# Will this change to a Trainium2 kernel pass its check?

The kernel runs 3 model parts in a row (bitnet, griffin, tinyllama) on the 8 cores of one Trainium2 chip. It is written with Tile and Bass and kept as a source tree under src/, which a build step joins into one file. The check builds it, runs it in the instruction-level simulator with the race detector on, and compares the outputs with a reference. The source before the change passes.

## The change

~~~diff
--- a/src/bitnet/attention.py
+++ b/src/bitnet/attention.py
@@ -45,8 +45,11 @@
         nmx, total, inv = (sm[:, j, 5 * self.c + self.i : 5 * self.c + self.i + 1] for j in range(3))
         nc.vector.reduce_max(nmx, s, axis=self.k.X, negate=True)
         nc.scalar.activation(self.p, s, ACT.Exp, bias=nmx, accum_out=total)
-        nc.vector.reciprocal(inv, total)
-        nc.gpsimd.tensor_scalar_mul(self.p, self.p, inv)
+        self.sums = total, inv
+    def normalize(self):
+        total, inv = self.sums
+        self.k.nc.vector.reciprocal(inv, total)
+        self.k.nc.gpsimd.tensor_scalar_mul(self.p, self.p, inv)
     def turn(self):
         nc, a = self.k.nc, self.k.arena
         ps = a.bank("tp", (OWN, 4, OWN), BF16)
@@ -75,6 +78,8 @@
         if step < len(tiles):
             tiles[step].scores()
             tiles[step].softmax()
+        if 0 <= step - 1 < len(tiles):
+            tiles[step - 1].normalize()
         if 0 <= step - LAG_TURN < len(tiles):
             tiles[step - LAG_TURN].turn()
         if 0 <= step - LAG_MIX:
@@ -82,7 +87,7 @@
             tiles[done].mix()
             if done % 5 == 4:
                 c = done // 5
-                landed.append(k.landing.data(c, 8 * MIX))
+                landed.append(k.landing.data(f"b_mix{c}", 8 * MIX))
                 by_core = landed[c].rearrange("p (r n) -> p r n", r=8)
                 k.exchange.gather((by_core, k.arena[f"b_mix{c}"][:], "R p n -> S p R n"))
     return landed
--- a/src/bitnet/mlp.py
+++ b/src/bitnet/mlp.py
@@ -1,6 +1,6 @@
 from src.bitnet.config import D, EPS, FFC, FFR, KC, MAIN, OWN, REM0, TC
 from src.common.layout import chunks, in_blocks, in_runs, own_columns
-from src.common.mm import ACT, chain, side_by_side
+from src.common.mm import ACT, chain
 from src.common.norms import rstd_from_sums
 from src.common.sums import added, partial
 def load(k):
@@ -11,10 +11,15 @@
         k.stream.load(a["b_wgu"][:, 16:, j, :], in_blocks(w[REM0:, :]), packet=2 * FFC)
 def load_down(k):
     a, w = k.arena, k.ins["bitnet_w_down"]
-    k.nc.gpsimd.memset(a["b_wdr"][:32, :], 0.0)
+    k.nc.gpsimd.memset(a["b_wdr"][:], 0.0)
     for m in range(3):
         k.stream.load(a["b_wd"][:, m, :], w[m * 128 : (m + 1) * 128, :])
     k.stream.load(a["b_wdr"][16:64, :], w[384:FFC, :])
+def pair_up(k):
+    for j in range(2):
+        k.nc.gpsimd.tensor_copy(k.arena["b_wgur"][:, :, j, :], k.arena["b_wgu"][:, :, j, FFC - 64 :])
+    for c in range(2):
+        k.nc.gpsimd.memset(k.arena[f"b_hidr{c}"][64:, :], 0.0)
 def scales(k, c, sums):
     nc, a = k.nc, k.arena
     ps = a.bank("misc", (128, 512))
@@ -34,7 +39,7 @@
     nc.vector.tensor_mul(r3, r3, rs)
 def gated(k, dst, c, turn, gate, up, n):
     nc, a = k.nc, k.arena
-    relu, act = (a["b_gated"][:n, turn % 3, j, :] for j in range(2))
+    relu, act = (a["b_gated"][:n, turn % 2, j, :] for j in range(2))
     nc.scalar.activation(relu, gate, ACT.Relu)
     nc.vector.tensor_mul(act, relu, up)
     nc.vector.tensor_mul(relu, relu, a[f"b_r3{c}"][:n, 1, :])
@@ -46,24 +51,22 @@
     def group(m):
         gate, up = (a.bank("acc", (128, TC)) for _ in range(2))
         for j, ps in enumerate((gate, up)):
-            chain(nc, ps[:], ((w[:, i, j, m * 128 : (m + 1) * 128], rhs[i]) for i in range(KC)))
+            last = chain(nc, ps[:], ((w[:, i, j, m * 128 : (m + 1) * 128], rhs[i]) for i in range(KC)))
         if m == 0:
             scales(k, c, sums)
+            k.stream.hold(last)
         gated(k, a[f"b_hid{c}"][:, m, :], c, m, gate[:], up[:], 128)
     def last():
         ps = a.bank("acc", (128, TC))
-        side_by_side(
-            nc,
-            [ps[64 * j : 64 * j + 64, :] for j in range(2)],
-            [[(w[:, i, j, FFC - 64 : FFC], rhs[i]) for j in range(2)] for i in range(KC)],
-        )
+        pairs = a["b_wgur"][:].rearrange("p i j n -> p i (j n)")
+        chain(nc, ps[:], ((pairs[:, i, :], rhs[i]) for i in range(KC)))
         up = a["b_gated"][64:128, 0, 1, :]
         nc.scalar.copy(up, ps[64:128, :])
         relu, act = a["b_gated"][:64, 0, 0, :], a["b_gated"][:64, 1, 0, :]
         nc.scalar.activation(relu, ps[:64, :], ACT.Relu)
         nc.vector.tensor_mul(act, relu, up)
         nc.vector.tensor_mul(relu, relu, a[f"b_r3{c}"][:64, 1, :])
-        nc.vector.tensor_mul(a[f"b_hidr{c}"][:], act, relu)
+        nc.vector.tensor_mul(a[f"b_hidr{c}"][:64], act, relu)
     return [lambda m=m: group(m) for m in range(3)] + [last]
 def down(k, c):
     a = k.arena
@@ -72,10 +75,10 @@
         return [(w[:, m, cols], hid[:, m, :]) for m in range(3)] + [(wr[:, cols], hidr[:])]
     main = lambda g: terms(slice(g // 2 * MAIN + g % 2, g // 2 * MAIN + MAIN, 2))
     rest = lambda g: terms(slice(REM0 + g * 128, REM0 + (g + 1) * 128))
-    part, partr = a[f"b_part{c}"], a[f"b_partr{c}"]
+    part, partr = a["b_part"], a["b_partr"]
     partial(k, part[:], 16, main)
     partial(k, partr[:], 4, rest)
-    landed = k.landing.data(c, 16 * TC + 8 * OWN)
+    landed = k.landing.data(f"b_sum{c}", 16 * TC + 8 * OWN)
     by_core = lambda ap: ap.rearrange("p (s n) -> p s n", s=8)
     k.exchange.scatter(
         (by_core(landed[:, : 16 * TC]), by_core(part[:]), "R p S n -> S p R n"),
@@ -84,8 +87,8 @@
     return landed
 def finish(k, c, landed):
     nc, a = k.nc, k.arena
-    ps = added(k, landed[:, : 16 * TC], 2)
-    nc.vector.tensor_add(a[f"b_y{c}"][:], ps[:].rearrange("p (m t) -> p m t", m=2), a[f"b_x1{c}"][:])
-    ps = added(k, landed[:, 16 * TC :], 1)
-    nc.vector.tensor_add(a[f"b_yr{c}"][:], ps[:], a[f"b_x1r{c}"][:])
+    rest = added(k, landed[:, 16 * TC :], 1)
+    main = added(k, landed[:, : 16 * TC], 2)
+    nc.vector.tensor_add(a[f"b_y{c}"][:], main[:].rearrange("p (m t) -> p m t", m=2), a[f"b_x1{c}"][:])
+    nc.vector.tensor_add(a[f"b_yr{c}"][:], rest[:], a[f"b_x1r{c}"][:])
 
--- a/src/bitnet/plan.py
+++ b/src/bitnet/plan.py
@@ -34,14 +34,17 @@
         Buf("b_xrr", (128, 2 * OWN), BF16, B_QKV, B_WO),
         Buf("b_wgu", (128, KC, 2, FFC), BF16, B_QKV, B_MLP),
         Buf("b_wd", (128, 3, D), BF16, B_QKV, B_MLP),
-        Buf("b_wdr", (64, D), BF16, B_QKV, B_MLP),
-        Buf("b_gated", (128, 3, 2, TC), F32, B_MLP, B_MLP),
+        Buf("b_wdr", (128, D), BF16, B_QKV, B_MLP),
+        Buf("b_wgur", (128, KC, 2, 64), BF16, B_ATT, B_MLP),
+        Buf("b_gated", (128, 2, 2, TC), F32, B_MLP, B_MLP),
+        Buf("b_part", (128, 8 * 2 * TC), BF16, B_MLP, G_IN),
+        Buf("b_partr", (128, 8 * OWN), BF16, B_MLP, G_IN),
     ]
     for c in "01":
         out += [
             Buf("b_mix" + c, (128, MIX), BF16, B_ATT, B_MLP),
-            Buf("b_x1" + c, (128, 2, TC), F32, B_WO, B_DOWN),
-            Buf("b_x1r" + c, (128, OWN), F32, B_WO, B_DOWN),
+            Buf("b_x1" + c, (128, 2, TC), F32, B_WO, G_IN),
+            Buf("b_x1r" + c, (128, OWN), F32, B_WO, G_IN),
             Buf("b_sq" + c, (128, 2, TC), BF16, B_WO, B_MLP),
             Buf("b_sqr" + c, (128, OWN), BF16, B_WO, B_MLP),
             Buf("b_xg" + c, (128, 2, TC), BF16, B_WO, B_DOWN),
@@ -49,9 +52,7 @@
             Buf("b_st" + c, (1, TC + OWN), F32, B_WO, B_DOWN),
             Buf("b_r3" + c, (128, 2, TC), F32, B_MLP, B_MLP),
             Buf("b_hid" + c, (128, 3, TC), BF16, B_MLP, B_MLP),
-            Buf("b_hidr" + c, (64, TC), BF16, B_MLP, B_MLP),
-            Buf("b_part" + c, (128, 8 * 2 * TC), BF16, B_MLP, G_IN),
-            Buf("b_partr" + c, (128, 8 * OWN), BF16, B_MLP, G_IN),
+            Buf("b_hidr" + c, (128, TC), BF16, B_ATT, B_MLP),
             Buf("b_y" + c, (128, 2, TC), BF16, B_MLP, G_MLP),
             Buf("b_yr" + c, (128, OWN), BF16, B_MLP, G_IN),
             Buf("b_ytok" + c, (OWN, 2, MAIN), BF16, B_DOWN, G_GATE),
--- a/src/bitnet/proj.py
+++ b/src/bitnet/proj.py
@@ -35,7 +35,7 @@
     nc.vector.tensor_scalar_mul(a[f"b_xgr{c}"][:], x1r[:], k.rows.col("b_gmr"))
 def hand_out(k, c):
     nc, a = k.nc, k.arena
-    landed = k.landing.data(c, 16 * TC + 8 * OWN)
+    landed = k.landing.data(f"b_x1{c}", 16 * TC + 8 * OWN)
     k.exchange.gather(
         share(landed[:, : 16 * TC], a[f"b_xg{c}"][:]),
         (landed[:, 16 * TC :].rearrange("p (r t) -> p r t", r=8), a[f"b_xgr{c}"][:], "R p t -> S p R t"),
--- a/src/common/arena.py
+++ b/src/common/arena.py
@@ -44,10 +44,14 @@
         self.bufs = {b.name: b for b in bufs}
         assert len(self.bufs) == len(bufs), "two buffers share a name"
         self.offsets = place(bufs)
-        self.tiles = {}
+        self.tiles, self.stage = {}, 0
+    def enter(self, stage):
+        assert stage > self.stage
+        self.stage = stage
     def __getitem__(self, name):
+        b = self.bufs[name]
+        assert b.first <= self.stage <= b.last, f"{name}: stages {b.first} to {b.last}, used in {self.stage}"
         if name not in self.tiles:
-            b = self.bufs[name]
             self.tiles[name] = self.sbuf.tile(list(b.shape), b.dtype, name=name, offset=self.offsets[name])
         return self.tiles[name]
     def bank(self, tag, shape, dtype=mybir.dt.float32):
--- a/src/common/landing.py
+++ b/src/common/landing.py
@@ -2,22 +2,23 @@
 from src.common.consts import ALWAYS
 from src.common.cores import BF16, F32
 SLOT = 3200
-SLOTS = 3
 STATS = 240
+SLOTS = {
+    "b_mix0": "a0", "b_x10": "a1", "b_sum0": "a2", "g_x0": "a0", "g_u0": "a1", "g_ts0": "a2", "g_x10": "a0", "g_sum0": "a1",
+    "b_mix1": "b0", "b_x11": "b1", "b_sum1": "b0", "g_x1": "b1", "g_u1": "b0", "g_ts1": "a1", "g_x11": "b0", "g_sum1": "b1",
+    "t_x": "b0", "t_mix": "b1", "t_y": "b0",
+}
 def buffers():
-    out = [Buf(f"l_data{c}{s}", (128, SLOT), BF16, *ALWAYS) for c in range(2) for s in range(SLOTS)]
+    out = [Buf("l_" + s, (128, SLOT), BF16, *ALWAYS) for s in sorted(set(SLOTS.values()))]
     return out + [Buf(f"l_stat{c}{s}", (8, STATS), F32, *ALWAYS) for c in range(2) for s in range(2)]
 class Landing:
     def __init__(self, k):
         self.k, self.turn = k, {}
     def aps(self):
         return [self.k.arena[b.name][:] for b in buffers()]
-    def data(self, c, width):
-        return self._next("data", c, SLOTS)[:, :width]
+    def data(self, name, width):
+        return self.k.arena["l_" + SLOTS[name]][:, :width]
     def stats(self, c, width):
-        return self._next("stat", c, 2)[:, :width]
-    def _next(self, kind, c, slots):
-        turn = self.turn.get((kind, c), -1) + 1
-        self.turn[kind, c] = turn
-        return self.k.arena[f"l_{kind}{c}{turn % slots}"]
+        turn = self.turn[c] = self.turn.get(c, -1) + 1
+        return self.k.arena[f"l_stat{c}{turn % 2}"][:, :width]
 
--- a/src/common/mm.py
+++ b/src/common/mm.py
@@ -4,7 +4,8 @@
 def chain(nc, out, terms):
     terms = list(terms)
     for i, (lhsT, rhs) in enumerate(terms):
-        nc.tensor.matmul(out, lhsT=lhsT, rhs=rhs, start=i == 0, stop=i == len(terms) - 1)
+        last = nc.tensor.matmul(out, lhsT=lhsT, rhs=rhs, start=i == 0, stop=i == len(terms) - 1)
+    return last
 def side_by_side(nc, outs, steps):
     steps = list(steps)
     for i, terms in enumerate(steps):
--- a/src/common/norms.py
+++ b/src/common/norms.py
@@ -1,9 +1,15 @@
-from src.common.mm import ACT, ALU, chain
+from src.common.arena import Buf
+from src.common.consts import ALWAYS
+from src.common.cores import F32
+from src.common.mm import ALU, chain
+from src.common.rsqrt import rsqrt
+def buffers():
+    return [Buf("n_mean", (128, 160), F32, *ALWAYS), Buf("n_step", (128, 160), F32, *ALWAYS)]
 def rstd_from_sums(k, out, sums, width, eps):
-    nc = k.nc
-    nc.vector.tensor_scalar(out, sums, 1.0 / width, eps, op0=ALU.mult, op1=ALU.add)
-    nc.scalar.activation(out, out, ACT.Sqrt)
-    nc.vector.reciprocal(out, out)
+    p, n = out.shape
+    mean, step = (k.arena[b][:p, :n] for b in ("n_mean", "n_step"))
+    k.nc.vector.tensor_scalar(mean, sums, 1.0 / width, eps, op0=ALU.mult, op1=ALU.add)
+    rsqrt(k, out, mean, step)
 def own_sums(k, row, squares):
     nc = k.nc
     ps, at = k.arena.bank("misc", (1, 512)), 0
--- /dev/null
+++ b/src/common/rsqrt.py
@@ -0,0 +1,14 @@
+from concourse import mybir
+from src.common.mm import ALU
+GUESS = 0x5F3759DF
+STEPS = 4
+def rsqrt(k, y, x, t):
+    nc = k.nc
+    bits = lambda ap: ap.bitcast(mybir.dt.int32)
+    nc.vector.tensor_scalar(bits(t), bits(x), 1, None, op0=ALU.logical_shift_right)
+    nc.vector.tensor_scalar(bits(y), bits(t), -1, GUESS, op0=ALU.mult, op1=ALU.add)
+    for _ in range(STEPS):
+        nc.vector.scalar_tensor_tensor(t, y, -0.5, y, op0=ALU.mult, op1=ALU.mult)
+        nc.vector.tensor_mul(t, t, x)
+        nc.vector.scalar_tensor_tensor(y, t, 1.5, y, op0=ALU.add, op1=ALU.mult)
+
--- a/src/common/stream.py
+++ b/src/common/stream.py
@@ -1,9 +1,17 @@
+from concourse import mybir
+SYNC = mybir.DependencyInfo(mybir.DependencyClass.Sync, mybir.DependencyReason.DATA)
 PACKET = 512
 class Stream:
     def __init__(self, k):
-        self.k = k
+        self.k, self.gate = k, None
+    def hold(self, until):
+        self.gate = until
     def load(self, dst, src, packet=PACKET):
-        return self.k.nc.sync.dma_start(out=dst, in_=src, max_dma_last_dim=packet)
+        load = self.k.nc.sync.dma_start(out=dst, in_=src, max_dma_last_dim=packet)
+        if self.gate is not None:
+            self.k.tc.add_manual_dep(load.ins, self.gate.ins.name, SYNC, reason="loads wait for an exchange")
+            self.gate = None
+        return load
     def small(self, dst, src):
         return self.k.nc.gpsimd.dma_start(out=dst, in_=src)
     def store(self, out, tile):
--- a/src/griffin/gates.py
+++ b/src/griffin/gates.py
@@ -25,22 +25,23 @@
             nc.scalar.activation(
                 a[f"g_{name}{c}"][:, m, :], ps[:], ACT.Tanh, bias=h[:, bias + m : bias + m + 1], scale=0.5
             )
-    for m in range(2):
-        recur(k, c, m)
-    ts = k.landing.data(c, 16 * n)
+    recur(k, c)
+    ts = k.landing.data(f"g_ts{c}", 16 * n)
     k.exchange.gather(share(ts, a[f"g_ts{c}"][:]))
     return ts
-def recur(k, c, m):
+def recur(k, c):
     nc, a = k.nc, k.arena
-    keep, feed, root, trail, u = (a[f"g_{x}{c}"][:, m, :] for x in ("tr", "ti", "root", "trail", "uc"))
-    s = a["g_half"][:, m : m + 1]
-    nc.scalar.activation(keep, keep, ACT.Exp, bias=s, scale=s)
-    nc.vector.scalar_tensor_tensor(root, keep, -1.0, keep, op0=ALU.mult, op1=ALU.mult)
-    nc.vector.tensor_scalar(root, root, 0.25, 0.25, op0=ALU.mult, op1=ALU.add)
-    nc.scalar.activation(root, root, ACT.Sqrt)
-    nc.vector.scalar_tensor_tensor(feed, feed, 1.0, u, op0=ALU.add, op1=ALU.mult)
-    nc.vector.tensor_mul(feed, feed, root)
-    first = 0.0 if c == 0 else a[f"g_trail{c - 1}"][:, m, -1:]
-    nc.vector.tensor_tensor_scan(trail, keep, feed, first, op0=ALU.mult, op1=ALU.add)
-    nc.vector.tensor_mul(a[f"g_ts{c}"][:, m, :], trail, a[f"g_side{c}"][:, m, :])
+    keep, feed, root, trail, u = (a[f"g_{x}{c}"] for x in ("tr", "ti", "root", "trail", "uc"))
+    for m in range(2):
+        s = a["g_half"][:, m : m + 1]
+        nc.scalar.activation(keep[:, m, :], keep[:, m, :], ACT.Exp, bias=s, scale=s)
+    nc.vector.scalar_tensor_tensor(root[:], keep[:], -1.0, keep[:], op0=ALU.mult, op1=ALU.mult)
+    nc.vector.tensor_scalar(root[:], root[:], 0.25, 0.25, op0=ALU.mult, op1=ALU.add)
+    nc.scalar.activation(root[:], root[:], ACT.Sqrt)
+    nc.vector.scalar_tensor_tensor(feed[:], feed[:], 1.0, u[:], op0=ALU.add, op1=ALU.mult)
+    nc.vector.tensor_mul(feed[:], feed[:], root[:])
+    for m in range(2):
+        first = 0.0 if c == 0 else a[f"g_trail{c - 1}"][:, m, -1:]
+        nc.vector.tensor_tensor_scan(trail[:, m, :], keep[:, m, :], feed[:, m, :], first, op0=ALU.mult, op1=ALU.add)
+    nc.vector.tensor_mul(a[f"g_ts{c}"][:], trail[:], a[f"g_side{c}"][:])
 
--- a/src/griffin/handover.py
+++ b/src/griffin/handover.py
@@ -7,7 +7,7 @@
     y, xg, sq, st = (a[f"{x}{c}"] for x in ("b_y", "g_xg", "g_sq", "g_st"))
     for m in range(2):
         nc.vector.tensor_scalar_mul(xg[:, m, :], y[:, m, :n], k.rows.col("g_g_a", m))
-    landed = k.landing.data(c, 16 * n)
+    landed = k.landing.data(f"g_x{c}", 16 * n)
     k.exchange.gather(share(landed, xg[:]))
     nc.scalar.activation(sq[:], y[:, :, :n], ACT.Square)
     own_sums(k, st[:], [[sq[:, m, :] for m in range(2)]])
--- a/src/griffin/inputs.py
+++ b/src/griffin/inputs.py
@@ -23,7 +23,7 @@
         u = a["g_u"][:, m, TAPS - 1 + t0 : TAPS - 1 + t0 + n]
         nc.scalar.activation(u, tmp, ACT.Identity, bias=k.rows.col("g_b_u", m))
         convolve(k, c, m)
-    u = k.landing.data(c, 16 * n)
+    u = k.landing.data(f"g_u{c}", 16 * n)
     k.exchange.gather(share(u, a[f"g_ub{c}"][:]))
     return u
 def convolve(k, c, m):
--- a/src/griffin/mlp.py
+++ b/src/griffin/mlp.py
@@ -13,7 +13,7 @@
     nc, a, n = k.nc, k.arena, CHUNKS[c][1]
     w, x, rs = a["g_wgu"], chunks(landed, n), a[f"g_rs2{c}"]
     def group(m):
-        gate, up = (a["g_gated"][:, m % 3, j, :n] for j in range(2))
+        gate, up = (a["g_gated"][:, m % 2, j, :n] for j in range(2))
         for j, dst in enumerate((gate, up)):
             ps = a.bank("acc", (128, n))
             chain(nc, ps[:], ((w[:, i, j, m * 128 : (m + 1) * 128], x[i]) for i in range(KC)))
@@ -30,7 +30,7 @@
         cols = slice(g // 2 * MAIN + g % 2, g // 2 * MAIN + MAIN, 2)
         return [(w[:, m, cols], hid[:, m, :]) for m in range(FFC // 128)]
     partial(k, part[:], 16, terms)
-    landed = k.landing.data(c, 16 * n)
+    landed = k.landing.data(f"g_sum{c}", 16 * n)
     by_core = lambda ap: ap.rearrange("p (s n) -> p s n", s=8)
     k.exchange.scatter((by_core(landed), by_core(part[:]), "R p S n -> S p R n"))
     return landed
--- a/src/griffin/plan.py
+++ b/src/griffin/plan.py
@@ -5,14 +5,16 @@
 VECTORS = ("g_a", "b_y", "b_u", "rate", "b_r", "b_i", "b_o", "g_m")
 def buffers():
     out = [
-        Buf("g_wyu", (128, KC, 2, MAIN), BF16, B_WO, G_GATE),
-        Buf("g_wri", (128, KC, 2, MAIN), BF16, B_WO, G_WO),
-        Buf("g_wo", (128, KC, MAIN), BF16, B_WO, G_MLP),
-        Buf("g_wgu", (128, KC, 2, FFC), BF16, B_DOWN, G_DOWN),
+        Buf("g_wyu", (128, KC, 2, MAIN), BF16, B_MLP, G_GATE),
+        Buf("g_wri", (128, KC, 2, MAIN), BF16, B_MLP, G_WO),
+        Buf("g_wo", (128, KC, MAIN), BF16, B_MLP, G_MLP),
+        Buf("g_wgu", (128, KC, 2, FFC), BF16, B_MLP, G_DOWN),
         Buf("g_wd", (128, FFC // 128, D), BF16, B_DOWN, G_DOWN),
         Buf("g_u", (128, 2, TAPS - 1 + TOKENS), F32, B_DOWN, G_GATE),
-        Buf("g_half", (128, 8), F32, B_DOWN, G_WO),
-        Buf("g_gated", (128, 3, 2, CHUNKS[0][1]), F32, G_MLP, G_DOWN),
+        Buf("g_half", (128, 8), F32, B_WO, G_WO),
+        Buf("g_gated", (128, 2, 2, CHUNKS[0][1]), F32, G_MLP, G_DOWN),
+        Buf("g_part0", (128, 8 * 2 * CHUNKS[0][1]), BF16, G_MLP, T_QKV),
+        Buf("g_part1", (128, 8 * 2 * CHUNKS[1][1]), BF16, G_MLP, T_QKV),
     ]
     for c, (_, n) in enumerate(CHUNKS):
         c = str(c)
@@ -35,7 +37,6 @@
             Buf("g_x1" + c, (128, 2, n), F32, G_WO, G_DOWN),
             Buf("g_x1g" + c, (128, 2, n), BF16, G_WO, G_DOWN),
             Buf("g_hid" + c, (128, FFC // 128, n), BF16, G_MLP, G_DOWN),
-            Buf("g_part" + c, (128, 8 * 2 * n), BF16, G_MLP, T_QKV),
             Buf("g_y" + c, (128, 2, n), BF16, G_DOWN, T_WO),
             Buf("g_ytok" + c, (80, 2, MAIN), BF16, G_DOWN, T_WO),
         ]
--- a/src/griffin/proj.py
+++ b/src/griffin/proj.py
@@ -14,7 +14,7 @@
             x1[:, m, :], ps[:], col("g_b_o", m), a[f"b_y{c}"][:, m, :n], op0=ALU.add, op1=ALU.add
         )
         nc.scalar.activation(x1g[:, m, :], x1[:, m, :], ACT.Copy, scale=col("g_g_m", m))
-    landed = k.landing.data(c, 16 * n)
+    landed = k.landing.data(f"g_x1{c}", 16 * n)
     k.exchange.gather(share(landed, x1g[:]))
     sq, st = a[f"g_sq{c}"], a[f"g_st2{c}"]
     nc.scalar.activation(sq[:], x1[:], ACT.Square)
--- a/src/schedule.py
+++ b/src/schedule.py
@@ -7,7 +7,7 @@
 from src.bitnet import proj as b_proj
 from src.bitnet import qkv as b_qkv
 from src.bitnet import rotary as b_rot
-from src.common import consts, landing
+from src.common import consts, landing, norms, stages
 from src.common.cores import Cores
 from src.common.exchange import Exchange
 from src.common.rows import Rows
@@ -28,7 +28,7 @@
 ENGINE = mybir.EngineType
 ORDERED = {ENGINE.PE, ENGINE.Activation, ENGINE.DVE, ENGINE.Pool, ENGINE.SP}
 def buffers(rows):
-    own = consts.buffers() + rows.buffers() + landing.buffers()
+    own = consts.buffers() + rows.buffers() + landing.buffers() + norms.buffers()
     return own + b_plan.buffers() + g_plan.buffers() + t_plan.buffers()
 def vectors():
     rows = Rows()
@@ -65,43 +65,52 @@
     b_qkv.trade(k, kv)
     b_rot.query_tables(k)
     b_qkv.q(k)
+    k.arena.enter(stages.B_ATT)
     mixes = b_att.attention(k)
+    k.arena.enter(stages.B_WO)
     k.rows.turn(k)
     b_inputs.residual(k)
     return mixes
 def bitnet_mlp(k, mixes):
-    for load in (g_in.load, g_gates.load, g_proj.load, t_cache.load_keys):
-        load(k)
+    b_mlp.pair_up(k)
+    g_gates.constants(k)
     x1, y, out = [], {}, {}
     for c in range(2):
         b_proj.project(k, c, mixes[c])
         x1.append(b_proj.hand_out(k, c))
+    k.arena.enter(stages.B_MLP)
     def down(c):
         y[c] = b_mlp.down(k, c)
     def finish(c):
         b_mlp.finish(k, c, y[c])
         out[c] = g_hand.hand_over(k, c)
-    weave(b_mlp.gate_up(k, 0, *x1[0]), (4, [lambda: down(0)]))
+    def load():
+        for part in (g_in.load, g_gates.load, g_proj.load, g_mlp.load):
+            part(k)
+    weave(b_mlp.gate_up(k, 0, *x1[0]), (1, [load]), (4, [lambda: down(0)]))
     weave(b_mlp.gate_up(k, 1, *x1[1]), (2, [lambda: finish(0)]), (4, [lambda: down(1)]))
+    k.arena.enter(stages.B_DOWN)
     b_out.output(k, 0)
-    g_mlp.load(k)
+    t_cache.load_keys(k)
     g_mlp.load_down(k)
-    g_gates.constants(k)
+    t_cache.load_values(k)
     t_rot.matrices(k)
     t_rot.mask(k)
     return out, lambda: finish(1)
 def griffin(k, x, finish_bitnet):
     u, ts, x1, y = {}, {}, {}, {}
+    k.arena.enter(stages.G_IN)
     u[0] = g_in.u_branch(k, 0, *x[0])
     g_in.side_branch(k, 0, x[0][0])
     finish_bitnet()
     t_cache.turn_keys(k, 0, 32)
     b_out.output(k, 1)
+    k.arena.enter(stages.G_GATE)
     ts[0] = g_gates.gates(k, 0, u[0])
     u[1] = g_in.u_branch(k, 1, *x[1])
     g_in.side_branch(k, 1, x[1][0])
     t_cache.turn_keys(k, 32, 60)
-    t_cache.load_rest(k)
+    k.arena.enter(stages.G_WO)
     t_cache.load_weights(k)
     k.outputs.store(0)
     x1[0] = g_proj.project(k, 0, ts[0])
@@ -112,8 +121,10 @@
         g_mlp.finish(k, c, y[c])
     def down(c):
         y[c] = g_mlp.down(k, c)
+    k.arena.enter(stages.G_MLP)
     weave(g_mlp.gate_up(k, 0, *x1[0]), (2, [project]))
     weave(g_mlp.gate_up(k, 1, *x1[1]), (4, [lambda: down(1), lambda: down(0)]))
+    k.arena.enter(stages.G_DOWN)
     finish(1)
     out = t_qkv.hand_over(k)
     finish(0)
@@ -121,10 +132,14 @@
         g_out.output(k, c)
     return out
 def tinyllama(k, x, sums):
+    k.arena.enter(stages.T_QKV)
     t_qkv.project(k, x, sums)
     t_qkv.turn(k)
+    k.arena.enter(stages.T_ATT)
     banks, new = t_att.scores(k)
     t_att.maxima(k, banks, new)
     t_att.weights(k, banks, new)
-    t_out.output(k, t_att.mix(k))
+    mixes = t_att.mix(k)
+    k.arena.enter(stages.T_WO)
+    t_out.output(k, mixes)
 
--- a/src/tinyllama/attention.py
+++ b/src/tinyllama/attention.py
@@ -99,7 +99,7 @@
     for g in range(2):
         src = lambda ap: ap.rearrange("p n (h g) -> p h n g", g=2)[:, :, :, g]
         nc.vector.tensor_mul(a["t_mix"][64 * g : 64 * g + 64], src(odd[:]), src(rec[:]))
-    landed = k.landing.data(1, 8 * COLS // 2)
+    landed = k.landing.data("t_mix", 8 * COLS // 2)
     k.exchange.gather((landed.rearrange("p (r n) -> p r n", r=8), a["t_mix"][:].rearrange("p h n -> p (h n)"), "R p n -> S p R n"))
     return landed
 
--- a/src/tinyllama/cache.py
+++ b/src/tinyllama/cache.py
@@ -9,10 +9,10 @@
     k.stream.load(a["t_wq"][:], in_runs(k.ins["tinyllama_w_q"], KC))
     for j, name in enumerate(("k", "v")):
         k.stream.load(a["t_wkv"][:, :, 64 * j : 64 * j + 64], in_runs(k.ins["tinyllama_w_" + name], KC))
-def load_rest(k):
+    k.stream.load(a["t_wo"][:], in_blocks(k.ins["tinyllama_w_o"]))
+def load_values(k):
     a = k.arena
     k.stream.load(a["t_vc"][:], k.ins["tinyllama_v_past"].rearrange("n o (p c) e -> p (n o) c e", c=BLOCKS), packet=640)
-    k.stream.load(a["t_wo"][:], in_blocks(k.ins["tinyllama_w_o"]))
 def turn_keys(k, lo, hi):
     nc, a = k.nc, k.arena
     keys = a["t_kc"][:].rearrange("p n c e -> p (n c e)")
--- a/src/tinyllama/output.py
+++ b/src/tinyllama/output.py
@@ -21,7 +21,7 @@
         nc.tensor.transpose(ps[:, m * 128 : (m + 1) * 128], y[:, m, :], a["c_ident"][:])
     for m in range(2):
         nc.scalar.copy(own_columns(tok[:], m), ps[:, m * 128 : (m + 1) * 128])
-    every = k.landing.data(1, 8 * MAIN)[:SEQS]
+    every = k.landing.data("t_y", 8 * MAIN)[:SEQS]
     k.exchange.gather((every.rearrange("p (r f) -> p r f", r=8), tok[:], "R p f -> S p R f"))
     k.stream.store(k.outs[2][:, :], every)
 
--- a/src/tinyllama/plan.py
+++ b/src/tinyllama/plan.py
@@ -1,13 +1,13 @@
 from src.common.arena import Buf
 from src.common.cores import BF16, F32
-from src.common.stages import B_DOWN, B_WO, G_DOWN, G_GATE, G_IN, G_WO, T_ATT, T_QKV, T_WO
+from src.common.stages import B_DOWN, G_DOWN, G_GATE, G_IN, G_WO, T_ATT, T_QKV, T_WO
 from src.tinyllama.config import BLOCKS, COLS, DH, GROUPS, KC, MAIN, OWN, SEQS
 def buffers():
     return [
         Buf("t_wq", (128, KC, GROUPS * DH), BF16, G_WO, T_QKV),
         Buf("t_wkv", (128, KC, 2 * DH), BF16, G_WO, T_QKV),
-        Buf("t_kc", (128, OWN, BLOCKS, DH), BF16, B_WO, G_GATE),
-        Buf("t_vc", (128, OWN, BLOCKS, DH), BF16, G_WO, T_ATT),
+        Buf("t_kc", (128, OWN, BLOCKS, DH), BF16, B_DOWN, G_GATE),
+        Buf("t_vc", (128, OWN, BLOCKS, DH), BF16, B_DOWN, T_ATT),
         Buf("t_kT", (128, OWN * BLOCKS // 2, 128), BF16, G_IN, T_ATT),
         Buf("t_wo", (128, KC, MAIN), BF16, G_WO, T_WO),
         Buf("t_rot", (128, 2, 128), BF16, B_DOWN, T_QKV),
--- a/src/tinyllama/qkv.py
+++ b/src/tinyllama/qkv.py
@@ -11,7 +11,7 @@
     y, sq = a["g_y1"][:, :, at : at + SEQS], a["t_sq"]
     for m in range(2):
         nc.vector.tensor_scalar_mul(a["t_xg"][:, m, :], y[:, m, :], k.rows.col("t_g_a", m))
-    landed = k.landing.data(1, 16 * SEQS)
+    landed = k.landing.data("t_x", 16 * SEQS)
     k.exchange.gather(share(landed, a["t_xg"][:]))
     nc.scalar.activation(sq[:], y, ACT.Square)
     own_sums(k, a["t_st"][:], [[sq[:, m, :] for m in range(2)]])
~~~

## Review

The change moves landing buffers to a named slot table, adds stage checks to the arena, gives the two chunks of bitnet shared partial-sum tiles and adds a manual load dependency. Which files exist under src, so that the exchange, the stages and the tile users named in the change can be opened by their true paths?

~~~text
$ wc -l src/*
    1 src/NAME
   88 src/bitnet/attention.py
   19 src/bitnet/config.py
   71 src/bitnet/inputs.py
   90 src/bitnet/mlp.py
   14 src/bitnet/output.py
   67 src/bitnet/plan.py
   47 src/bitnet/proj.py
   48 src/bitnet/qkv.py
   34 src/bitnet/rotary.py
  206 src/build.py
   54 src/common/arena.py
   25 src/common/consts.py
   11 src/common/cores.py
   70 src/common/exchange.py
   22 src/common/landing.py
   11 src/common/layout.py
   18 src/common/mm.py
   23 src/common/norms.py
   30 src/common/outputs.py
   54 src/common/rows.py
    1 src/common/stages.py
   10 src/common/stream.py
   33 src/common/sums.py
   11 src/common/weave.py
   11 src/griffin/config.py
   45 src/griffin/gates.py
   14 src/griffin/handover.py
   44 src/griffin/inputs.py
   40 src/griffin/mlp.py
    6 src/griffin/output.py
   46 src/griffin/plan.py
   22 src/griffin/proj.py
   34 src/main.py
  129 src/schedule.py
  104 src/tinyllama/attention.py
   27 src/tinyllama/cache.py
   12 src/tinyllama/config.py
   26 src/tinyllama/output.py
   43 src/tinyllama/plan.py
   42 src/tinyllama/qkv.py
   33 src/tinyllama/rotary.py
 1736 total
~~~

The file list gave the paths. How does src/common/exchange.py count and guard arrivals, landings and sends?

~~~text
$ cat -n src/common/exchange.py | sed -n '1,70p'
1	from concourse import mybir
2	from concourse.libnrt import ArmIdentity, get_dma_mask_from_physical
3	from src.common.cores import CORES, GROUP
4	POOL = [mybir.EngineType.Pool]
5	SETS = 40
6	UNSETTLED = 3
7	ENGINES = 8
8	PHYSICAL = {(arm.node_id_4, arm.logical): int(arm) % 128 for arm in (ArmIdentity(i, n=512) for i in range(512))}
9	class Exchange:
10	    def __init__(self, k, landings):
11	        self.k, self.landings, self.pending = k, landings, []
12	    def __enter__(self):
13	        self.scope = self.k.tc.collective(replica_groups=GROUP, shared_outs=self.landings, sems=2 * SETS)
14	        self.cc = self.scope.__enter__()
15	        self.free = list(zip(self.cc.sems[::2], self.cc.sems[1::2]))
16	        return self
17	    def __exit__(self, *error):
18	        if error[0] is None:
19	            self._settle(0)
20	        return self.scope.__exit__(*error)
21	    def _settle(self, keep):
22	        while len(self.pending) > keep:
23	            sem, count, sources = self.pending.pop(0)
24	            self.cc.wait_inc(sem, count, acquire_for_writing=sources, block_collective=True)
25	    def _sent(self, read, count, sources):
26	        self.pending.append((read, count, sources))
27	        self._settle(UNSETTLED)
28	    def gather(self, *moves):
29	        self._broadcast(moves, "repeat")
30	    def scatter(self, *moves):
31	        self._broadcast(moves, "rearrange")
32	    def _broadcast(self, moves, kind):
33	        (sem, read), total, sources = self.free.pop(0), 0, []
34	        for dst, src, pattern, *plain in moves:
35	            total += self.cc.remote_dma_broadcast_einops(dst, src, remote_sem=sem, local_sem=read, **{kind: pattern})
36	            sources += plain or [src]
37	        self.cc.wait_inc(sem, total, acquire=[m[0] for m in moves])
38	        self._sent(read, self.k.nc.gpsimd.remote_dma_broadcast_local_sem_inc * len(moves), sources)
39	    def to_sibling(self, *moves):
40	        sem, read = self.free.pop(0)
41	        for arm in self.k.tc.SwitchCoreId(POOL, n=128):
42	            self._send(arm, arm.pa.phys ^ 1, sem, read, moves)
43	        self._sent(read, ENGINES * len(moves), [m[1] for m in moves])
44	        self.cc.wait_inc(sem, ENGINES * len(moves), acquire=[m[0] for m in moves])
45	    def to_first(self, *moves):
46	        sem, read = self.free.pop(0)
47	        for arm in self.k.tc.SwitchCoreId(POOL, n=512):
48	            rank = arm.logical % CORES
49	            first = PHYSICAL[arm.node_id_4, arm.logical - rank]
50	            self._send(arm, first, sem, read, [(dst(rank), src) for dst, src in moves])
51	            if rank == 0:
52	                total = ENGINES * len(moves) * CORES
53	                self.cc.wait_inc(sem, total, acquire=[dst(r) for dst, _ in moves for r in range(CORES)])
54	        self._sent(read, ENGINES * len(moves), [m[1] for m in moves])
55	    def _send(self, arm, target, sem, read, moves):
56	        for dst, src in moves:
57	            self.cc.remote_dma(
58	                dst,
59	                src,
60	                remote_sem=sem,
61	                local_sem=read,
62	                pid=target % CORES,
63	                routing_id=arm.pa.rid,
64	                dma_engine_mask=engines(arm.pa.phys, target),
65	            )
66	def engines(src, dst):
67	    mask = get_dma_mask_from_physical(src, dst)
68	    while mask.bit_count() > ENGINES:
69	        mask &= mask - 1
70	    return mask
~~~

exchange.py keeps up to 3 sends unsettled (line 27), and a settle is what gives sources back for writing (line 24). Hazards so far: b_part written for c=1 before its c=0 send settles, reused landing slots, the hold dependency, psum reuse in finish, arena stage assertions. How many sends does hand_over add?

~~~text
$ cat -n src/griffin/handover.py | sed -n '1,14p'
1	from src.common.layout import share
2	from src.common.mm import ACT
3	from src.common.norms import own_sums, share_sums
4	from src.griffin.config import CHUNKS
5	def hand_over(k, c):
6	    nc, a, n = k.nc, k.arena, CHUNKS[c][1]
7	    y, xg, sq, st = (a[f"{x}{c}"] for x in ("b_y", "g_xg", "g_sq", "g_st"))
8	    for m in range(2):
9	        nc.vector.tensor_scalar_mul(xg[:, m, :], y[:, m, :n], k.rows.col("g_g_a", m))
10	    landed = k.landing.data(c, 16 * n)
11	    k.exchange.gather(share(landed, xg[:]))
12	    nc.scalar.activation(sq[:], y[:, :, :n], ACT.Square)
13	    own_sums(k, st[:], [[sq[:, m, :] for m in range(2)]])
14	    return landed, share_sums(k, c, st[:])
~~~

hand_over issues one gather at line 11 and a share_sums at line 14. The number of sends between b_sum0 and the second write of b_part is not known yet. Where do the lib/concourse sources define wait_inc and its acquire_for_writing and block_collective arguments?

~~~text
$ grep -rnE 'acquire_for_writing|block_collective|def add_manual_dep|def wait_inc|def collective' lib/concourse
(library or docs, not printed)
~~~

The grep pointed to lib/concourse/tile.py lines 607 to 806. What rules does tile.py state there for sources and settled sends?

~~~text
$ cat -n lib/concourse/tile.py | sed -n '600,679p'
(library or docs, not printed)
~~~

tile.py lines 632 to 668 showed that a send with a local slot is not tracked for completion; the kernel itself has to announce the completion, by a wait_inc on that slot that names the source in acquire_for_writing. How many sends does share_sums in src/common/norms.py add?

~~~text
$ cat -n src/common/norms.py | sed -n '1,23p'
1	from src.common.mm import ACT, ALU, chain
2	def rstd_from_sums(k, out, sums, width, eps):
3	    nc = k.nc
4	    nc.vector.tensor_scalar(out, sums, 1.0 / width, eps, op0=ALU.mult, op1=ALU.add)
5	    nc.scalar.activation(out, out, ACT.Sqrt)
6	    nc.vector.reciprocal(out, out)
7	def own_sums(k, row, squares):
8	    nc = k.nc
9	    ps, at = k.arena.bank("misc", (1, 512)), 0
10	    for group in squares:
11	        m = group[0].shape[-1]
12	        chain(nc, ps[:, at : at + m], [(k.arena["c_ones"][:, 0:1], sq) for sq in group])
13	        at += m
14	    nc.vector.tensor_copy(row, ps[:, :at])
15	def share_sums(k, c, row):
16	    rows = k.landing.stats(c, row.shape[-1])
17	    k.exchange.gather((rows, row, "R p n -> S (R p) n"))
18	    return rows
19	def rstd_of_rows(k, out, rows, width, eps):
20	    ps = k.arena.bank("misc", (128, 512))
21	    n = rows.shape[-1]
22	    k.nc.tensor.matmul(ps[:, :n], lhsT=k.arena["c_ones8"][:], rhs=rows, start=True, stop=True)
23	    rstd_from_sums(k, out, ps[:, :n], width, eps)
~~~

share_sums holds one gather, so hand_over adds two sends. In src/bitnet/mlp.py, which tiles does the original down read and fill?

~~~text
$ cat -n src/bitnet/mlp.py | sed -n '1,80p'
1	from src.bitnet.config import D, EPS, FFC, FFR, KC, MAIN, OWN, REM0, TC
2	from src.common.layout import chunks, in_blocks, in_runs, own_columns
3	from src.common.mm import ACT, chain, side_by_side
4	from src.common.norms import rstd_from_sums
5	from src.common.sums import added, partial
6	def load(k):
7	    a = k.arena
8	    for j, name in enumerate(("gate", "up")):
9	        w = k.ins["bitnet_w_" + name]
10	        k.stream.load(a["b_wgu"][:, :16, j, :], in_runs(w[:REM0, :], 16), packet=2 * FFC)
11	        k.stream.load(a["b_wgu"][:, 16:, j, :], in_blocks(w[REM0:, :]), packet=2 * FFC)
12	def load_down(k):
13	    a, w = k.arena, k.ins["bitnet_w_down"]
14	    k.nc.gpsimd.memset(a["b_wdr"][:32, :], 0.0)
15	    for m in range(3):
16	        k.stream.load(a["b_wd"][:, m, :], w[m * 128 : (m + 1) * 128, :])
17	    k.stream.load(a["b_wdr"][16:64, :], w[384:FFC, :])
18	def scales(k, c, sums):
19	    nc, a = k.nc, k.arena
20	    ps = a.bank("misc", (128, 512))
21	    nc.tensor.matmul(ps[:, :TC], lhsT=a["c_ones8"][:], rhs=sums[:, :TC], start=True, stop=True)
22	    for h in range(2):
23	        nc.tensor.matmul(
24	            ps[:, h * OWN : (h + 1) * OWN],
25	            lhsT=a["c_half"][:, h, :],
26	            rhs=sums[:, TC:],
27	            start=False,
28	            stop=True,
29	            skip_group_check=True,
30	        )
31	    rs, r3 = a[f"b_r3{c}"][:, 0, :], a[f"b_r3{c}"][:, 1, :]
32	    rstd_from_sums(k, rs, ps[:, :TC], D, EPS)
33	    nc.vector.tensor_mul(r3, rs, rs)
34	    nc.vector.tensor_mul(r3, r3, rs)
35	def gated(k, dst, c, turn, gate, up, n):
36	    nc, a = k.nc, k.arena
37	    relu, act = (a["b_gated"][:n, turn % 3, j, :] for j in range(2))
38	    nc.scalar.activation(relu, gate, ACT.Relu)
39	    nc.vector.tensor_mul(act, relu, up)
40	    nc.vector.tensor_mul(relu, relu, a[f"b_r3{c}"][:n, 1, :])
41	    nc.vector.tensor_mul(dst, act, relu)
42	def gate_up(k, c, landed, sums):
43	    nc, a, w = k.nc, k.arena, k.arena["b_wgu"]
44	    rest = landed[:, 16 * TC :].rearrange("p (j t) -> p j t", j=4)
45	    rhs = chunks(landed, TC) + [rest[:, j, :] for j in range(4)]
46	    def group(m):
47	        gate, up = (a.bank("acc", (128, TC)) for _ in range(2))
48	        for j, ps in enumerate((gate, up)):
49	            chain(nc, ps[:], ((w[:, i, j, m * 128 : (m + 1) * 128], rhs[i]) for i in range(KC)))
50	        if m == 0:
51	            scales(k, c, sums)
52	        gated(k, a[f"b_hid{c}"][:, m, :], c, m, gate[:], up[:], 128)
53	    def last():
54	        ps = a.bank("acc", (128, TC))
55	        side_by_side(
56	            nc,
57	            [ps[64 * j : 64 * j + 64, :] for j in range(2)],
58	            [[(w[:, i, j, FFC - 64 : FFC], rhs[i]) for j in range(2)] for i in range(KC)],
59	        )
60	        up = a["b_gated"][64:128, 0, 1, :]
61	        nc.scalar.copy(up, ps[64:128, :])
62	        relu, act = a["b_gated"][:64, 0, 0, :], a["b_gated"][:64, 1, 0, :]
63	        nc.scalar.activation(relu, ps[:64, :], ACT.Relu)
64	        nc.vector.tensor_mul(act, relu, up)
65	        nc.vector.tensor_mul(relu, relu, a[f"b_r3{c}"][:64, 1, :])
66	        nc.vector.tensor_mul(a[f"b_hidr{c}"][:], act, relu)
67	    return [lambda m=m: group(m) for m in range(3)] + [last]
68	def down(k, c):
69	    a = k.arena
70	    hid, hidr, w, wr = a[f"b_hid{c}"], a[f"b_hidr{c}"], a["b_wd"], a["b_wdr"]
71	    def terms(cols):
72	        return [(w[:, m, cols], hid[:, m, :]) for m in range(3)] + [(wr[:, cols], hidr[:])]
73	    main = lambda g: terms(slice(g // 2 * MAIN + g % 2, g // 2 * MAIN + MAIN, 2))
74	    rest = lambda g: terms(slice(REM0 + g * 128, REM0 + (g + 1) * 128))
75	    part, partr = a[f"b_part{c}"], a[f"b_partr{c}"]
76	    partial(k, part[:], 16, main)
77	    partial(k, partr[:], 4, rest)
78	    landed = k.landing.data(c, 16 * TC + 8 * OWN)
79	    by_core = lambda ap: ap.rearrange("p (s n) -> p s n", s=8)
80	    k.exchange.scatter(
~~~

How are the part tiles written inside partial of src/common/sums.py, and what does added read and allocate?

~~~text
$ cat -n src/common/sums.py | sed -n '1,33p'
1	from concourse import mybir
2	from src.common.mm import evacuate
3	BANK = 512
4	def partial(k, dst, groups, terms):
5	    nc = k.nc
6	    n = dst.shape[-1] // groups
7	    per = BANK // n
8	    for g0 in range(0, groups, per):
9	        count = min(per, groups - g0)
10	        ps = k.arena.bank("acc", (128, per * n))
11	        for g in range(count):
12	            pairs = terms(g0 + g)
13	            for i, (lhsT, rhs) in enumerate(pairs):
14	                nc.tensor.matmul(
15	                    ps[:, g * n : (g + 1) * n], lhsT=lhsT, rhs=rhs, start=i == 0, stop=i == len(pairs) - 1
16	                )
17	        evacuate(k, dst[:, g0 * n : (g0 + count) * n], ps[:, : count * n])
18	def added(k, landed, groups):
19	    nc = k.nc
20	    width = landed.shape[-1] // 8
21	    n = width // groups
22	    ps = k.arena.bank("acc", (128, width))
23	    for g in range(groups):
24	        for r in range(8):
25	            at = r * width + g * n
26	            nc.tensor.matmul(
27	                ps[:, g * n : (g + 1) * n],
28	                lhsT=k.arena["c_ident"][:],
29	                rhs=landed[:, at : at + n],
30	                start=r == 0,
31	                stop=r == 7,
32	            )
33	    return ps
~~~

partial fills the part tile through evacuate, and added takes one acc bank. In which order does src/common/weave.py run extra work such as finish(0) and down(1) among the groups?

~~~text
$ cat -n src/common/weave.py | sed -n '1,11p'
1	def weave(steps, *others):
2	    at = {}
3	    for index, more in others:
4	        at.setdefault(index, []).extend(more)
5	    for i, step in enumerate(steps):
6	        for one in at.pop(i, ()):
7	            one()
8	        step()
9	    for index in sorted(at):
10	        for one in at[index]:
11	            one()
~~~

With UNSETTLED at 3 the pending list after finish(0) is b_sum0, g_x0 and its statistics, and weave puts down(1) after that. b_sum0 is then unsettled as b_part is refilled. How many acc and misc banks does src/main.py create, now that finish holds two acc results together?

~~~text
$ cat -n src/main.py | sed -n '1,34p'
1	from contextlib import ExitStack
2	from types import SimpleNamespace
3	from concourse import mybir
4	from src.common.arena import Arena
5	from src.common.landing import Landing
6	from src.common.outputs import Outputs
7	from src.common.stream import Stream
8	from src.griffin.plan import VECTORS
9	from src.schedule import buffers, run, vectors
10	ALL = ("core_a", "core_b", "hbm")
11	PAIR = ("core_a", "core_b")
12	BANKS = {"acc": 5, "tp": 2, "misc": 1}
13	def input_shard_spec():
14	    columns = [f"griffin_w_{n}" for n in ("y", "u", "r", "i", "o", "mgate", "mup")]
15	    columns += ["bitnet_w_gate", "bitnet_w_up", "griffin_taps", "tinyllama_w_o"]
16	    rows = ["bitnet_w_down", "griffin_w_mdown"]
17	    by_pair = [f"tinyllama_w_{n}" for n in "qkv"]
18	    vectors = [f"griffin_{n}" for n in VECTORS] + ["tinyllama_g_a"]
19	    caches = ("tinyllama_k_past", "tinyllama_v_past")
20	    return (
21	        dict.fromkeys(columns, (None, ALL))
22	        | dict.fromkeys(rows, (ALL, None))
23	        | dict.fromkeys(by_pair, (None, PAIR))
24	        | dict.fromkeys(vectors, (ALL,))
25	        | dict.fromkeys(caches, ("hbm", PAIR, None, None))
26	    )
27	def tile_stack_bitnet_griffin_tinyllama_kernel(tc, ins, outs):
28	    with ExitStack() as stack:
29	        sbuf = stack.enter_context(tc.sbuf_pool(name="arena", bufs=1))
30	        psum = {t: stack.enter_context(tc.psum_pool(name="banks_" + t, bufs=n)) for t, n in BANKS.items()}
31	        k = SimpleNamespace(tc=tc, nc=tc.nc, ins=ins, outs=outs, rows=vectors(), X=mybir.AxisListType.X)
32	        k.arena = Arena(sbuf, psum, buffers(k.rows))
33	        k.rows.k, k.stream, k.landing, k.outputs = k, Stream(k), Landing(k), Outputs(k, 2)
34	        run(k)
~~~

BANKS gives five acc. The earlier grep pointed to lib/concourse/tile_rust.pyi line 675. Does add_manual_dep take the arguments that stream.py passes?

~~~text
$ cat -n lib/concourse/tile_rust.pyi | sed -n '672,696p'
(library or docs, not printed)
~~~

add_manual_dep matches. What do mm.py lines 1 to 18 show, in particular which engines write the part tile in evacuate?

~~~text
$ cat -n src/common/mm.py | sed -n '1,18p'
1	from concourse import mybir
2	ACT = mybir.ActivationFunctionType
3	ALU = mybir.AluOpType
4	def chain(nc, out, terms):
5	    terms = list(terms)
6	    for i, (lhsT, rhs) in enumerate(terms):
7	        nc.tensor.matmul(out, lhsT=lhsT, rhs=rhs, start=i == 0, stop=i == len(terms) - 1)
8	def side_by_side(nc, outs, steps):
9	    steps = list(steps)
10	    for i, terms in enumerate(steps):
11	        for out, (lhsT, rhs) in zip(outs, terms, strict=True):
12	            nc.tensor.matmul(out, lhsT=lhsT, rhs=rhs, start=i == 0, stop=i == len(steps) - 1)
13	def evacuate(k, dst, ps):
14	    k.evacuated = getattr(k, "evacuated", -1) + 1
15	    if k.evacuated % 2:
16	        k.nc.scalar.copy(dst, ps)
17	    else:
18	        k.nc.vector.tensor_copy(dst, ps)
~~~

mm.py lines 13 to 18 show scalar and vector writing the part tile. Does the check report a race on b_part, refilled for c=1 while b_sum0 is unsettled?

## Verdict

1. The change merges b_part0/b_part1 into b_part, and b_partr likewise. down(0) scatters from it and down(1) refills it.
2. Before, each chunk had its own source, so no refill needed a wait.
3. Tile does not track the completion of a send with local_sem (tile.py 632-641); this kernel holds later writers of a source by the wait_inc in _settle that names it (exchange.py 21-24), with UNSETTLED = 3.
4. After down(0), b_sum0 is last in pending. finish(0) at weave step 2 adds g_x0 and its sums (handover.py 11, 14; norms.py 17). Pending is then b_sum0, g_x0, sums: 3, so b_sum0 stays unsettled. down(1) at step 4 writes b_part through scalar and vector (mm.py 13-18) with no wait for the completion of that send. The arrival wait before added (exchange.py 37) concerns landings, not completion of this core's reads.
5. Five acc banks (main.py 12) hold both results of finish.
6. The hold waits for a matmul that precedes the loads; add_manual_dep accepts the arguments.
7. Landing slots: not every reader file was read, so this stays open. Stage uses, the integer rsqrt and the attention lag were not fully read: open, weighed lower.
8. The heaviest risk is step 4: a data race on b_part.

Forecast: data race.

## The check

~~~text
tile_stack_bitnet_griffin_tinyllama.py: 41 modules, 1631 lines
E   concourse.bass_interp.WorkerRaceCondition: Worker process crashed during simulation: 1 (exit code 1), 2 (exit code 1), 3 (exit code 1), 4 (exit code 1), 5 (exit code 1), 6 (exit code 1), 7 (exit code 1), 8 (exit code 1)
E   Worker 1 raised bass_rust.RaceCondition: Single-core race (core 0)
E   WRITE(b_part_1335) without proper synchronization with prior op READ(b_part_1335) that updates collective_15_88 to 16, but this WRITE only waited on collective_15_88 >= 0. The prior op reads the source of core 0's remote-DMA group 11: 7 of 8 directions arrived; core 0 semaphore 115: arrival value 2, this WRITE is ordered after 32; core 6 semaphore 115: arrival value 26, this WRITE is ordered after 0; core 5 semaphore 115: arrival value 26, this WRITE is ordered after 0; core 1 semaphore 115: arrival value 26, this WRITE is ordered after 0; core 4 semaphore 115: arrival value 26, this WRITE is ordered after 0; core 3 semaphore 115: arrival value 26, this WRITE is ordered after 0; core 2 semaphore 115: arrival value 26, this WRITE is ordered after 0 (semaphore values counted in increments since the start of the program).
E   Prior Instruction I-1433 :  PL RemoteDMABroadcastHostgenTriggerAnt wait:S[Activation_88]>=47 out=[dt.bfloat16@l_a2_153_set:[[3200, 128], [1, 2560]]] in=[dt.bfloat16@b_part_1335_set:[[2560, 128], [1, 2560]]] contiguous_bytes=640 remote_sem=115 remote_sem_name=collective_14_88 local_sem_update=SyncUpdate(sync_type='semaphore', id=116, ant_name='collective_15_88', update_mode='sem-add-imm', update_value=16, update_reg=None) src_stride_d=640 src_stride_i=262144 src_stride_j=0 dst_stride_s=640 dst_stride_i=262144 dst_stride_j=0 dim_i=128 dim_j=1 dst_shared=False cce=0 cce_dtype=0 replica_group_size=8 port_peer_only=False  layer=timed_kernel
E   Current Instruction I-1683 : DVE TensorCopy wait:S[PE_88]>=790 out=[dt.bfloat16@b_part_1335_set:[[2560, 128], [1, 480]]] in=[dt.float32@ps_acc_1670_set:[[480, 128], [1, 480]]]  update:S[DVE_88]++1 layer=timed_kernel
E   Prior READ AP: PhysicalAccessPattern(ap=[[2560, 128], [1, 320]], offset=0, dtype=dt.bfloat16, dynamic_ap_info=None, memref='b_part_1335', memsetref='b_part_1335_set', shape_register=None, bass_ap=None)
E   Current WRITE AP: PhysicalAccessPattern(ap=[[2560, 128], [1, 480]], offset=0, dtype=dt.bfloat16, dynamic_ap_info=None, memref='b_part_1335', memsetref='b_part_1335_set', shape_register=None, bass_ap=None)
E   Shadow view of prior READ:261
E   Shadow view of current WRITE:1032
E   Prior Instruction Traceback:
E     File "test_sim_stack_bitnet_griffin_tinyllama.py", line 1161, in test_tile_stack_bitnet_griffin_tinyllama
E       _rtest()
E     File "test_sim_stack_bitnet_griffin_tinyllama.py", line 867, in test_tile_stack_bitnet_griffin_tinyllama
E       _ret = tile_stack_bitnet_griffin_tinyllama_kernel(tc, ins, outs)
E     File "src/main.py:34, in tile_stack_bitnet_griffin_tinyllama_kernel
E       schedule__run(k)
E     File "src/schedule.py:49, in schedule__run
E       griffin_in = schedule__bitnet_mlp(k, mixes)
E     File "src/schedule.py:90, in schedule__bitnet_mlp
E       common_weave__weave(bitnet_mlp__gate_up(k, 0, *x1[0]), (1, [load]), (4, [lambda: down(0)]))
E     File "src/common/weave.py:11, in common_weave__weave
E       one()
E     File "src/schedule.py:90, in <lambda>
E       common_weave__weave(bitnet_mlp__gate_up(k, 0, *x1[0]), (1, [load]), (4, [lambda: down(0)]))
E     File "src/schedule.py:83, in down
E       y[c] = bitnet_mlp__down(k, c)
E     File "src/bitnet/mlp.py:83, in bitnet_mlp__down
E       k.exchange.scatter(
E     File "src/common/exchange.py:31, in scatter
E       self._broadcast(moves, "rearrange")
E     File "src/common/exchange.py:35, in _broadcast
E       total += self.cc.remote_dma_broadcast_einops(dst, src, remote_sem=sem, local_sem=read, **{kind: pattern})
E     File "concourse/tile.py", line 989, in remote_dma_broadcast_einops
E     File "concourse/bass.py", line 830, in remote_dma_broadcast_einops
E   Current Instruction Traceback:
E     File "test_sim_stack_bitnet_griffin_tinyllama.py", line 1161, in test_tile_stack_bitnet_griffin_tinyllama
E       _rtest()
E     File "test_sim_stack_bitnet_griffin_tinyllama.py", line 867, in test_tile_stack_bitnet_griffin_tinyllama
...
E     File "src/common/mm.py:19, in common_mm__evacuate
E       k.nc.vector.tensor_copy(dst, ps)
E   caused by RuntimeError: in instruction I-1683: OpDebugInfo(OpDebugInfoData { op_name: None, tensorizer_id: None, filename: Some("tile_stack_bitnet_griffin_tinyllama.py"), lineno: Some(425), bass_funcname: Some("common_mm__evacuate"), kernel_name: Some("test_tile_stack_bitnet_griffin_tinyllama:timed_kernel"), 
E   (The other workers' errors are in this exception's `raised`, and on stderr.)
1 failed
~~~

## Finding the cause

The check reported a race between the DVE copy into b_part (I-1683) and the read by the RemoteDMABroadcast of down(0) (I-1433), with the copy waiting on nothing of the local semaphore. Does one settle more before down(1) order the two, without doubling the part tiles?

The message names b_part: I-1433, the scatter of down(0) at src/bitnet/mlp.py line 83, reads it and updates collective_15_88 to 16, while I-1683, a DVE TensorCopy of a later evacuate, writes it having waited on that semaphore for 0. The lines of the change that share one tile are part, partr = a["b_part"], a["b_partr"] in src/bitnet/mlp.py, with one Buf each in plan.py. A writer of the source is held by the wait_inc of _settle, line 24 of exchange.py. After down(0), finish(0) adds the sends g_x0 and its sums (handover.py lines 11 and 14). The pending list is then b_sum0, g_x0, sums, three entries; UNSETTLED = 3 (line 6) leaves all three unsettled when down(1) refills b_part.

~~~diff
--- a/src/common/exchange.py
+++ b/src/common/exchange.py
@@ -3,7 +3,7 @@
 from src.common.cores import CORES, GROUP
 POOL = [mybir.EngineType.Pool]
 SETS = 40
-UNSETTLED = 3
+UNSETTLED = 2
 ENGINES = 8
 PHYSICAL = {(arm.node_id_4, arm.logical): int(arm) % 128 for arm in (ArmIdentity(i, n=512) for i in range(512))}
 class Exchange:
~~~

With two sends left unsettled, the sums send of finish(0) settles b_sum0 before down(1) is traced, so both engines that refill b_part and b_partr wait for 16 increments per move. The race should vanish and the check likely passes, with the shared tiles kept; a second fault in unread parts remains possible.

~~~text
tile_stack_bitnet_griffin_tinyllama.py: 41 modules, 1631 lines
Relative error of output 0 in the simulator: 5.390e-03
Relative error of output 1 in the simulator: 6.940e-03
Relative error of output 2 in the simulator: 7.001e-03
1 passed
~~~

## Why

In src/bitnet/mlp.py the change gives both chunks one b_part. down(0) scatters from it, finish(0) adds two sends, g_x0 and its sums, and down(1) refills it. With UNSETTLED = 3 in src/common/exchange.py all three stay pending, so the wait_inc in _settle that names b_part is not traced before the refill. The RaceCondition names this pair: broadcast I-1433 reads b_part and updates collective_15_88 to 16; DVE copy I-1683 writes it, having waited on that semaphore for 0. With UNSETTLED = 2 as the one edit, the check passed; that constant also settles the kernel's other sends earlier. In these runs, a part tile per chunk held with three sends left unsettled, the shared tile failed with three, and it held with two, where the scatter is settled before the refill.

Read before the verdict: src/common/exchange.py:1-70, src/griffin/handover.py:1-14, lib/concourse/tile.py:600-679, src/common/norms.py:1-23, src/bitnet/mlp.py:1-80, src/common/sums.py:1-33, src/common/weave.py:1-11, src/main.py:1-34, lib/concourse/tile_rust.pyi:672-696, src/common/mm.py:1-18.
